# Will this change to a Trainium2 kernel pass its check?

The kernel runs 3 model parts in a row (electra, cnx2, lstm) on the 8 cores of one Trainium2 chip. It is written with Tile and Bass and kept as a source tree under src/, which a build step joins into one file. The check builds it, runs it in the instruction-level simulator with the race detector on, and compares the outputs with a reference. The source before the change passes.

## The change

~~~diff
--- a/src/lstm/chunks.py
+++ b/src/lstm/chunks.py
@@ -12,7 +12,7 @@
         return self.rows == BATCH
     def tile(self, kit, name):
         return kit.tile(f"{name}{self.q}")
-CHUNKS = [Chunk(q, first, steps) for q, (first, steps) in enumerate(((0, 4), (4, 4), (8, 2), (10, 1), (11, 1)))]
-LANDING = (0, 1, 0, 2, 1)
+CHUNKS = [Chunk(q, first, steps) for q, (first, steps) in enumerate(((0, 4), (4, 4), (8, 3), (11, 1)))]
+LANDING = (0, 1, 0, 2)
 PIECES = sorted({c.piece for c in CHUNKS})
 
--- a/src/lstm/leave.py
+++ b/src/lstm/leave.py
@@ -7,9 +7,11 @@
 def total(kit, psum, ex, c):
     nc, parts, y2 = kit.nc, c.parts(kit), c.tile(kit, "y2_")
     ps = psum.tile([P, 512], F32, name="y2_ps", tag="one")
+    out = ps[0 : c.rows, 0:CELLS]
+    nc.tensor.matmul(out, lhsT=kit.tile(f"pick{c.piece}")[:], rhs=kit.norm8[:, 2, :], start=True, stop=False)
     for r in range(8):
-        nc.tensor.matmul(ps[0 : c.rows, 0:CELLS], lhsT=tables.columns_of(kit, c.piece, r), rhs=parts[:, r * CELLS : (r + 1) * CELLS], start=r == 0, stop=r == 7)
-    nc.vector.tensor_tensor(y2[:], ps[0 : c.rows, 0:CELLS], c.tile(kit, "base")[:], ALU.add)
+        nc.tensor.matmul(out, lhsT=tables.columns_of(kit, c.piece, r), rhs=parts[:, r * CELLS : (r + 1) * CELLS], start=False, stop=r == 7)
+    nc.vector.tensor_tensor(y2[:], out, c.tile(kit, "o_in")[:], ALU.add)
     ex.gather((landing(kit, c), y2[:], "R (g i) c -> S (R i) (g c)", dict(i=c.piece)))
 def store(kit, c):
     kit.store(kit.outs[2][c.start : c.start + c.rows, :], landing(kit, c))
--- a/src/lstm/mlp.py
+++ b/src/lstm/mlp.py
@@ -9,18 +9,16 @@
         for k in range(K):
             nc.tensor.matmul(out, lhsT=kit.w_mup[:, k, m * P : (m + 1) * P], rhs=h[:, :, k, :], start=k == 0, stop=k == K - 1)
         nc.scalar.activation(hid[:, m, :], ps[:, 0 : c.rows], ACT.Relu, bias=kit.l_col("b_mup", m), scale=1.0)
-def down(kit, psum, ex, c):
-    (narrow if c.narrow else wide)(kit, psum, ex, c)
-def wide(kit, psum, ex, c):
+def down(kit, psum, ex, c, n):
     nc, hid, part = kit.nc, c.tile(kit, "m_hid"), c.tile(kit, "part_out")
-    for n in range(DIM // WIDTH):
-        ps = psum.tile([P, 512], F32, name="mdown_ps", tag="one")
-        for k in range(KH):
-            nc.tensor.matmul(ps[0 : c.rows, :], lhsT=hid[:, k, :], rhs=kit.w_mdown[:, k, n * WIDTH : (n + 1) * WIDTH], start=k == 0, stop=k == KH - 1)
-        copy = nc.vector.tensor_copy if n % 2 else nc.scalar.copy
-        copy(part[0 : c.rows, n * WIDTH : (n + 1) * WIDTH], ps[0 : c.rows, :])
-    ex.scatter((c.parts(kit), part[0 : c.rows, :], "R (S i) c -> S (R i) c", dict(i=c.piece)))
-def narrow(kit, psum, ex, c):
+    ps = psum.tile([P, 512], F32, name="mdown_ps", tag="one")
+    for k in range(KH):
+        nc.tensor.matmul(ps[0 : c.rows, :], lhsT=hid[:, k, :], rhs=kit.w_mdown[:, k, n * WIDTH : (n + 1) * WIDTH], start=k == 0, stop=k == KH - 1)
+    copy = nc.vector.tensor_copy if n % 2 else nc.scalar.copy
+    copy(part[0 : c.rows, n * WIDTH : (n + 1) * WIDTH], ps[0 : c.rows, :])
+    if n == THIRDS - 1:
+        ex.scatter((c.parts(kit), part[0 : c.rows, :], "R (S i) c -> S (R i) c", dict(i=c.piece)))
+def down_at_once(kit, psum, ex, c):
     nc, hid, part = kit.nc, c.tile(kit, "m_hid"), c.tile(kit, "part_out")
     rows, half = slice(0, THIRDS * BATCH), WIDTH // 2
     for i in range(2):
--- a/src/lstm/norm.py
+++ b/src/lstm/norm.py
@@ -16,7 +16,6 @@
     mid, h = tile("n_mid", CELLS), c.tile(kit, "normed")[:]
     nc.vector.scalar_tensor_tensor(mid, v[:], both[:, 0:1], vectors[:, 0, :], ALU.subtract, ALU.mult)
     nc.vector.scalar_tensor_tensor(h, mid, var, vectors[:, 1, :], ALU.mult, ALU.add)
-    nc.vector.tensor_tensor(c.tile(kit, "base")[:], v[:], vectors[:, 2, :], ALU.add)
 def turned(kit, psum, ex, c):
     nc, n, h, out = kit.nc, c.rows, c.tile(kit, "normed"), c.tile(kit, "hT_out")
     ident = kit.ident[0:n, 0:n]
--- a/src/lstm/pipeline.py
+++ b/src/lstm/pipeline.py
@@ -5,12 +5,12 @@
 GAPS = {
     0: [("fill", 1, 0), ("load", 0)], 1: [("fill", 1, 1), ("load", 1)], 2: [("fill", 2, 0), ("load", 2)], 3: [("fill", 2, 1), ("load", 3)],
     4: [("project", 0), ("load", 4)], 5: [("fill", 3, 0), ("norm", 0), ("load", 5)], 6: [("turn", 0), ("fill", 3, 1), ("load", 6)],
-    7: [("up", 0), ("old", 1, 0)], 8: [("project", 1), ("old", 1, 1)], 9: [("down", 0), ("norm", 1), ("old", 0, 0)],
-    10: [("turn", 1), ("project", 2), ("total", 0), ("old", 0, 1)], 11: [("up", 1), ("project", 3), ("norm", 2)],
+    7: [("up", 0), ("old", 1, 0)], 8: [("project", 1), ("down", 0, 0), ("old", 1, 1)], 9: [("down", 0, 1), ("norm", 1), ("old", 0, 0)],
+    10: [("turn", 1), ("down", 0, 2), ("old", 0, 1)], 11: [("project", 2), ("up", 1)],
 }
 TAIL = [
-    ("turn", 2), ("down", 1), ("norm", 3), ("project", 4), ("store", 0), ("turn", 3), ("up", 2), ("total", 1), ("norm", 4), ("down", 2), ("up", 3),
-    ("down", 3), ("store", 1), ("turn", 4), ("total", 2), ("total", 3), ("store", 2), ("up", 4), ("down", 4), ("total", 4), ("store", 3), ("store", 4),
+    ("norm", 2), ("project", 3), ("down", 1, 0), ("turn", 2), ("down", 1, 1), ("norm", 3), ("down", 1, 2), ("turn", 3), ("up", 2), ("total", 0), ("store", 0),
+    ("down", 2, 0), ("down", 2, 1), ("down", 2, 2), ("up", 3), ("down", 3), ("total", 1), ("store", 1), ("total", 2), ("total", 3), ("store", 2), ("store", 3),
 ]
 class Pipeline:
     def __init__(self, kit, work, psum, ex, stream):
@@ -36,8 +36,8 @@
         norm.turned(self.kit, self.psum, self.ex, CHUNKS[q])
     def up(self, q):
         mlp.up(self.kit, self.psum, CHUNKS[q])
-    def down(self, q):
-        mlp.down(self.kit, self.psum, self.ex, CHUNKS[q])
+    def down(self, q, *third):
+        (mlp.down if third else mlp.down_at_once)(self.kit, self.psum, self.ex, CHUNKS[q], *third)
     def total(self, q):
         leave.total(self.kit, self.psum, self.ex, CHUNKS[q])
     def store(self, q):
--- a/src/lstm/plan.py
+++ b/src/lstm/plan.py
@@ -18,12 +18,12 @@
         Buffer("l_b_o", [1, CELLS], BF, "start", "tail"),
         Buffer("w_mup", [P, K, HID], BF, "enter", "tail"),
         Buffer("w_mdown", [P, KH, DIM], BF, "enter", "tail"),
-        Buffer("norm8", [8, 3, CELLS], BF, "start", "conv1"),
+        Buffer("norm8", [8, 3, CELLS], BF, "start", "tail"),
     ]
     for n in PIECES:
         out += [
-            Buffer(f"pick{n}", [8, 8 * n], BF, "conv1", "conv1"),
-            Buffer(f"vectors{n}", [8 * n, 3, CELLS], BF, "conv1", "tail"),
+            Buffer(f"pick{n}", [8, 8 * n], BF, "conv1", "tail"),
+            Buffer(f"vectors{n}", [8 * n, 2, CELLS], BF, "conv1", "tail"),
             Buffer(f"spread{n}", [8 * n, 15 * n], BF, "conv1", "tail"),
             Buffer(f"mean{n}", [8 * n, 8 * n], F32, "conv1", "tail"),
         ]
@@ -35,7 +35,6 @@
             Buffer(f"o_out{q}", [P, CELLS], F32, "steps", "tail"),
             Buffer(f"normed{q}", [c.rows, CELLS], BF, "steps", "tail"),
             Buffer(f"o_in{q}", [c.rows, CELLS], F32, "start", "tail"),
-            Buffer(f"base{q}", [c.rows, CELLS], F32, "steps", "tail"),
             Buffer(f"y2_{q}", [c.rows, CELLS], BF, "steps", "tail"),
             Buffer(f"hT_out{q}", [P, K, c.piece], BF, "steps", "tail"),
             Buffer(f"hT_in{q}", [P, 8, K, c.piece], BF, "start", "tail"),
--- a/src/lstm/project.py
+++ b/src/lstm/project.py
@@ -1,32 +1,20 @@
-from src.common.kit import ALU, F32, P
+from src.common.kit import F32, P
 from src.lstm.config import BATCH, CELLS, K, THIRDS, state_column
 def run(kit, psum, ex, c):
-    (narrow if c.narrow else wide)(kit, psum, ex, c)
-def state(kit, step, k):
-    col = state_column(k)
-    return kit.trail[:, step, col : col + BATCH]
-def wide(kit, psum, ex, c):
-    out = c.tile(kit, "o_out")[0 : c.rows, :]
+    nc, out, x = kit.nc, c.tile(kit, "o_out"), c.tile(kit, "x_cols")
     ps = psum.tile([P, 512], F32, name="proj_ps", tag="one")
-    rows = [ps[st * BATCH : (st + 1) * BATCH, 0:CELLS] for st in range(c.steps)]
-    for st in range(c.steps):
-        kit.nc.tensor.matmul(rows[st], lhsT=kit.ones_row[:, 0:BATCH], rhs=kit.l_b_o[:], start=True, stop=False)
+    width = CELLS // THIRDS if c.narrow else CELLS
+    tiles = [(c.first, slice(j * width, (j + 1) * width)) for j in range(THIRDS)] if c.narrow else [(c.first + st, slice(0, CELLS)) for st in range(c.steps)]
+    band = lambda i: slice(i * BATCH, (i + 1) * BATCH)
+    all_rows = slice(0, len(tiles) * BATCH)
+    for i, (step, cols) in enumerate(tiles):
+        nc.tensor.matmul(ps[band(i), 0:width], lhsT=kit.ones_row[:, 0:BATCH], rhs=kit.l_b_o[:, cols], start=True, stop=False)
+        nc.tensor.matmul(ps[band(i), 0:width], lhsT=kit.ident[all_rows, band(i)], rhs=x[all_rows, 0:width], start=False, stop=False)
     for k in range(K):
-        for st in range(c.steps):
-            kit.nc.tensor.matmul(rows[st], lhsT=state(kit, c.first + st, k), rhs=kit.l_w_o[:, k, :], start=False, stop=k == K - 1)
-    kit.nc.vector.tensor_tensor(out, ps[0 : c.rows, 0:CELLS], c.tile(kit, "x_cols")[0 : c.rows, :], ALU.add)
-    ex.scatter((c.tile(kit, "o_in")[:], out, "R (S i) c -> S (R i) c", dict(i=c.piece)))
-def narrow(kit, psum, ex, c):
-    n = CELLS // THIRDS
-    part, cols = slice(0, THIRDS * BATCH), [slice(j * n, (j + 1) * n) for j in range(THIRDS)]
-    out, x = c.tile(kit, "o_out")[part, 0:n], c.tile(kit, "x_cols")[part, 0:n]
-    ps = psum.tile([P, 512], F32, name="proj_ps", tag="one")
-    rows = [ps[j * BATCH : (j + 1) * BATCH, 0:n] for j in range(THIRDS)]
-    for j in range(THIRDS):
-        kit.nc.tensor.matmul(rows[j], lhsT=kit.ones_row[:, 0:BATCH], rhs=kit.l_b_o[:, cols[j]], start=True, stop=False)
-    for k in range(K):
-        for j in range(THIRDS):
-            kit.nc.tensor.matmul(rows[j], lhsT=state(kit, c.first, k), rhs=kit.l_w_o[:, k, cols[j]], start=False, stop=k == K - 1)
-    kit.nc.vector.tensor_tensor(out, ps[part, 0:n], x, ALU.add)
-    ex.scatter((c.tile(kit, "o_in")[:], out, "R (n S i) c -> S (R i) (n c)", dict(n=THIRDS, i=c.piece)))
+        for i, (step, cols) in enumerate(tiles):
+            at = state_column(k)
+            nc.tensor.matmul(ps[band(i), 0:width], lhsT=kit.trail[:, step, at : at + BATCH], rhs=kit.l_w_o[:, k, cols], start=False, stop=k == K - 1)
+    nc.scalar.copy(out[all_rows, 0:width], ps[all_rows, 0:width])
+    form, sizes = ("R (n S i) c -> S (R i) (n c)", dict(n=THIRDS, i=c.piece)) if c.narrow else ("R (S i) c -> S (R i) c", dict(i=c.piece))
+    ex.scatter((c.tile(kit, "o_in")[:], out[all_rows, 0:width], form, sizes))
 
--- a/src/lstm/tables.py
+++ b/src/lstm/tables.py
@@ -16,12 +16,10 @@
     nc.tensor.transpose(ps[0:8, 0:m], core[0:m, :], ident)
     nc.vector.tensor_copy(kit.tile(f"pick{n}")[:], ps[0:8, 0:m])
 def vectors(kit, psum, n):
-    m, wide = 8 * n, 2 * CELLS
-    for lo in (0, wide):
-        cols = min(3 * CELLS, lo + wide) - lo
-        ps = psum.tile([P, 512], F32, name="norm8_ps", tag="one")
-        kit.nc.tensor.matmul(ps[0:m, 0:cols], lhsT=kit.tile(f"pick{n}")[:], rhs=kit.norm8[:].rearrange("r v c -> r (v c)")[:, lo : lo + cols], start=True, stop=True)
-        kit.nc.scalar.copy(kit.tile(f"vectors{n}")[:].rearrange("p v c -> p (v c)")[:, lo : lo + cols], ps[0:m, 0:cols])
+    m, cols = 8 * n, 2 * CELLS
+    ps = psum.tile([P, 512], F32, name="norm8_ps", tag="one")
+    kit.nc.tensor.matmul(ps[0:m, 0:cols], lhsT=kit.tile(f"pick{n}")[:], rhs=kit.norm8[:, 0:2, :].rearrange("r v c -> r (v c)"), start=True, stop=True)
+    kit.nc.scalar.copy(kit.tile(f"vectors{n}")[:].rearrange("p v c -> p (v c)"), ps[0:m, 0:cols])
 def columns_of(kit, n, r):
     return kit.tile(f"spread{n}")[:, 7 * n - n * r : 15 * n - n * r]
 
--- a/src/schedule.py
+++ b/src/schedule.py
@@ -59,6 +59,7 @@
     ffn.up(kit, psum)
     taps.build(kit, 0, range(3, 6))
     ffn.down(kit, work, psum)
+    stream.run(cnx2_load.rest(kit))
     electra_out.send(kit, ex)
 def second_layer(kit, ex, work, psum, stream):
     nc = kit.nc
@@ -82,7 +83,7 @@
         warm.spin(kit, psum, 6)
         up.run(kit, work, psum, b)
         stream.hold(kit.tile(f"hid{b}")[0:1, 0, 0:16])
-        stream.run(lstm_load.drive(kit, 3) + lstm_load.projection(kit) if b else lstm_load.drive(kit, 0, 1))
+        stream.run(lstm_load.drive(kit, 2, 3) if b else lstm_load.drive(kit, 0, 1))
         down.partial(kit, work, psum, ex, b)
         if b == 0:
             taps.build(kit, 1, range(3, 5))
@@ -100,7 +101,7 @@
                 cnx2_out.turned(kit, ex, half)
         if b == 0:
             stream.hold(kit.u1[0:1, 5, 0:16])
-            stream.run(cnx2_load.rest(kit) + lstm_load.drive(kit, 2))
+            stream.run(lstm_load.projection(kit))
     cnx2_out.rows(kit, psum, ex)
 def third_layer(kit, ex, work, psum, stream):
     psum.use(gates_a=[0, 1], gates_b=[2, 3], one=[4, 5, 6])
~~~

## Review

The diff moves loads, lengthens the lifetimes of norm8 and pick, and merges two chunks into one of three steps, with LANDING shortened to (0, 1, 0, 2). This first look reads src/lstm/plan.py, named by a hunk, to ask which buffers are sized by chunk, which have a life from "start", and how the landing tiles are declared.

~~~text
$ cat -n src/lstm/plan.py | sed -n '1,70p'
1	from src.common.arena import Buffer
2	from src.common.kit import BF, F32, P
3	from src.lstm.chunks import CHUNKS, LANDING, PIECES
4	from src.lstm.config import BATCH, CELLS, DIM, GATES, HID, K, KH, STEPS, TRAIL, WIDE
5	def buffers():
6	    out = [
7	        Buffer("l_rows", [P, P], BF, "start", "mix"),
8	        Buffer("l_cols", [P, P], F32, "start", "tail"),
9	        Buffer("w_back", [P, K, GATES], BF, "start", "steps"),
10	        Buffer("w_in", [P, K, GATES], BF, "start", "steps"),
11	        Buffer("b_in", [1, GATES], BF, "start", "steps"),
12	        Buffer("h0", [BATCH, DIM], BF, "start", "drive"),
13	        Buffer("c0", [BATCH, CELLS], BF, "start", "drive"),
14	        Buffer("h0T", [P, K, BATCH], BF, "start", "steps"),
15	        Buffer("cell", [P, WIDE], F32, "start", "steps"),
16	        Buffer("zone", [P, STEPS * TRAIL], BF, "start", "tail"),
17	        Buffer("l_w_o", [P, K, CELLS], BF, "enter", "tail"),
18	        Buffer("l_b_o", [1, CELLS], BF, "start", "tail"),
19	        Buffer("w_mup", [P, K, HID], BF, "enter", "tail"),
20	        Buffer("w_mdown", [P, KH, DIM], BF, "enter", "tail"),
21	        Buffer("norm8", [8, 3, CELLS], BF, "start", "conv1"),
22	    ]
23	    for n in PIECES:
24	        out += [
25	            Buffer(f"pick{n}", [8, 8 * n], BF, "conv1", "conv1"),
26	            Buffer(f"vectors{n}", [8 * n, 3, CELLS], BF, "conv1", "tail"),
27	            Buffer(f"spread{n}", [8 * n, 15 * n], BF, "conv1", "tail"),
28	            Buffer(f"mean{n}", [8 * n, 8 * n], F32, "conv1", "tail"),
29	        ]
30	    out += [Buffer(f"part_in{i}", [P, DIM], BF, "start", "tail") for i in set(LANDING)]
31	    for c in CHUNKS:
32	        q = c.q
33	        out += [
34	            Buffer(f"x_cols{q}", [P, CELLS], BF, "drive", "tail"),
35	            Buffer(f"o_out{q}", [P, CELLS], F32, "steps", "tail"),
36	            Buffer(f"normed{q}", [c.rows, CELLS], BF, "steps", "tail"),
37	            Buffer(f"o_in{q}", [c.rows, CELLS], F32, "start", "tail"),
38	            Buffer(f"base{q}", [c.rows, CELLS], F32, "steps", "tail"),
39	            Buffer(f"y2_{q}", [c.rows, CELLS], BF, "steps", "tail"),
40	            Buffer(f"hT_out{q}", [P, K, c.piece], BF, "steps", "tail"),
41	            Buffer(f"hT_in{q}", [P, 8, K, c.piece], BF, "start", "tail"),
42	            Buffer(f"m_hid{q}", [P, KH, c.rows], BF, "steps", "tail"),
43	            Buffer(f"part_out{q}", [P, DIM], BF, "steps", "tail"),
44	        ]
45	    return out
~~~

Line 30 declares one part_in buffer per distinct LANDING value, and lines 31 to 44 one set per chunk; o_in, hT_in and part_in live from "start", x_cols from "drive". The diff's LANDING lets chunks 0 and 2 share part_in0. The question is how src/ uses LANDING, parts, landing, the chunk fields and the stage names that the arena accepts.

~~~text
$ grep -rnE 'LANDING|def parts|part_in|landing|PIECES|\.piece|\.narrow|CHUNKS|"enter"|"drive"|"conv1"|lstm_load|cnx2_load' src
src/cnx2/down.py:9:def landing(kit, b):
src/cnx2/down.py:35:        ex.scatter((landing(kit, b)[:, :, half, :], out[:, :, half, :], "R p S a t -> S p R a t"))
src/cnx2/down.py:38:    parts, xb, low, totals = landing(kit, b), kit.tile(f"xb{b}"), kit.tile(f"u{b + 1}"), []
src/cnx2/plan.py:9:        Buffer("u0", [P, 4, WINDOW], BF, "enter", "conv0"),
src/cnx2/plan.py:10:        Buffer("x1_full", [P, KD, WINDOW], F32, "down0", "conv1"),
src/cnx2/plan.py:21:            Buffer(f"c_w_up{b}", [P, KD, HID], BF, "enter" if b else "start", f"up{b}"),
src/cnx2/plan.py:22:            Buffer(f"c_w_down{b}", [P, KH, DIM], BF, "enter" if b else "start", f"down{b}"),
src/cnx2/plan.py:24:            Buffer(f"bl{b}", [P, KD], F32, "enter", f"down{b}"),
src/cnx2/plan.py:25:            Buffer(f"xb{b}", [P, KD, w], F32, "enter" if b == 0 else "conv1", f"down{b}"),
src/schedule.py:9:from src.cnx2 import down, enter, load as cnx2_load, out as cnx2_out, plan as cnx2_plan, taps, up
src/schedule.py:12:from src.lstm import load as lstm_load, plan as lstm_plan, start, tables
src/schedule.py:15:from src.lstm.chunks import CHUNKS, LANDING, PIECES
src/schedule.py:26:        ex.landing("zone", "size_in0", "size_in1", "y1T_in")
src/schedule.py:27:        ex.landing(*[f"part_in{i}" for i in set(LANDING)], *[f"{name}{c.q}" for c in CHUNKS for name in ("o_in", "hT_in")])
src/schedule.py:28:        ex.landing_in_dram("y0_d", [640, 512], BF)
src/schedule.py:29:        ex.landing_in_dram("y1_d", [384, 768], BF)
src/schedule.py:30:        for c in CHUNKS[:-1]:
src/schedule.py:31:            ex.landing_in_dram(f"y2_d{c.q}", [c.rows, DIM], BF)
src/schedule.py:42:    columns = [electra_load.vectors(kit), cnx2_load.vectors(kit), lstm_load.vectors(kit)]
src/schedule.py:44:    everyones, own = lstm_load.small(kit)
src/schedule.py:46:    stream.run(electra_load.own_rows(kit) + electra_load.rest(kit) + cnx2_load.gains(kit) + everyones + lstm_load.back(kit, 0, 1))
src/schedule.py:53:    stream.run(electra_load.last(kit) + cnx2_load.first(kit) + own + lstm_load.back(kit, 2, 3))
src/schedule.py:79:            for n in PIECES:
src/schedule.py:85:        stream.run(lstm_load.drive(kit, 3) + lstm_load.projection(kit) if b else lstm_load.drive(kit, 0, 1))
src/schedule.py:103:            stream.run(cnx2_load.rest(kit) + lstm_load.drive(kit, 2))
src/schedule.py:107:    for c in CHUNKS:
src/schedule.py:108:        stream.run(lstm_load.residual(kit, c))
src/common/arena.py:3:    "start", "qkv", "attend", "mix", "ffn", "enter", "conv0", "up0", "down0", "conv1", "up1", "down1", "leave", "drive", "steps", "tail",
src/common/exchange.py:6:        self.kit, self.count, self.landings, self.cc = kit, sems, [], None
src/common/exchange.py:7:    def landing(self, *names):
src/common/exchange.py:8:        self.landings += [self.kit.sb[name] for name in names]
src/common/exchange.py:9:    def landing_in_dram(self, name, shape, dtype):
src/common/exchange.py:11:        self.landings.append(self.kit.t[name])
src/common/exchange.py:14:        with self.kit.tc.collective(replica_groups=GROUP, shared_outs=[x[:] for x in self.landings], sems=self.count) as cc:
src/lstm/norm.py:4:    nc, v, vectors, n = kit.nc, c.tile(kit, "o_in"), kit.tile(f"vectors{c.piece}"), c.rows
src/lstm/norm.py:11:    nc.tensor.matmul(ps[0:n, 0:2], lhsT=kit.tile(f"mean{c.piece}")[:], rhs=mv, start=True, stop=True)
src/lstm/norm.py:30:        nc.vector.tensor_copy(out[part, 8:12, :], ps[part, P : P + n].rearrange("p (j h i) -> p j h i", h=2, i=c.piece)[:, :, half, :])
src/lstm/mlp.py:8:        out = ps[:, 0 : c.rows].rearrange("p (s i) -> p s i", i=c.piece)
src/lstm/mlp.py:13:    (narrow if c.narrow else wide)(kit, psum, ex, c)
src/lstm/mlp.py:22:    ex.scatter((c.parts(kit), part[0 : c.rows, :], "R (S i) c -> S (R i) c", dict(i=c.piece)))
(82 lines in all)
~~~

LANDING picks the part_in landings at schedule.py line 27, and src/common/arena.py line 3 sets the stage order, with "enter" after "ffn". Of the src/lstm lines printed there, mlp.py line 22 uses c.parts and none uses LANDING; the rest of the output was cut. From the first hunk, src/lstm/chunks.py is read whole: what do piece, narrow, parts and LANDING mean for chunks 0 to 3?

~~~text
$ cat -n src/lstm/chunks.py | sed -n '1,30p'
1	from src.lstm.config import BATCH
2	class Chunk:
3	    def __init__(self, q, first, steps):
4	        self.q, self.first, self.steps = q, first, steps
5	        self.rows = steps * BATCH
6	        self.piece = self.rows // 8
7	        self.start = first * BATCH
8	    def parts(self, kit):
9	        return kit.tile(f"part_in{LANDING[self.q]}")[0 : self.rows, :]
10	    @property
11	    def narrow(self):
12	        return self.rows == BATCH
13	    def tile(self, kit, name):
14	        return kit.tile(f"{name}{self.q}")
15	CHUNKS = [Chunk(q, first, steps) for q, (first, steps) in enumerate(((0, 4), (4, 4), (8, 2), (10, 1), (11, 1)))]
16	LANDING = (0, 1, 0, 2, 1)
17	PIECES = sorted({c.piece for c in CHUNKS})
~~~

This reads src/common/exchange.py, whose landing, scatter and gather are named by schedule.py lines 26 to 31 and by the diff's ex.gather and ex.scatter. The question is whether a remote write into a part_in tile waits for the other cores' earlier reads of the same tile, and which counts of semaphores are set.

~~~text
$ cat -n src/common/exchange.py | sed -n '1,60p'
1	from contextlib import contextmanager
2	from src.common.kit import CORES
3	GROUP = [list(range(CORES))]
4	class Exchange:
5	    def __init__(self, kit, sems):
6	        self.kit, self.count, self.landings, self.cc = kit, sems, [], None
7	    def landing(self, *names):
8	        self.landings += [self.kit.sb[name] for name in names]
9	    def landing_in_dram(self, name, shape, dtype):
10	        self.kit.t[name] = self.kit.nc.dram_tensor(name, shape, dtype)[:, :]
11	        self.landings.append(self.kit.t[name])
12	    @contextmanager
13	    def open(self):
14	        with self.kit.tc.collective(replica_groups=GROUP, shared_outs=[x[:] for x in self.landings], sems=self.count) as cc:
15	            self.cc, self.free = cc, list(cc.sems)
16	            yield
17	    def _send(self, parts, form):
18	        sem, total = self.free.pop(0), 0
19	        for out, src, pattern, *sizes in parts:
20	            total += self.cc.remote_dma_broadcast_einops(out, src, remote_sem=sem, sizes=sizes[0] if sizes else None, **{form: pattern})
21	        self.cc.wait_inc(sem, total, acquire=[part[0] for part in parts])
22	    def gather(self, *parts):
23	        self._send(parts, "repeat")
24	    def scatter(self, *parts):
25	        self._send(parts, "rearrange")
~~~

Lines 5, 6 and 15 of chunks.py give pieces 16, 16, 8, 4, 4 before; exchange.py line 21 passes no block_collective, and no line there names a peer's old readers. Open hazards: part_in0 overwritten by chunk 2's scatter before a remote total(0); weights loaded early over live bytes; piece 12 in the tables; semaphore count. In schedule.py, a hunk file, what stands around the moved loads and the chunks?

~~~text
$ cat -n src/schedule.py | sed -n '18,97p'
18	ENGINES = {getattr(mybir.EngineType, x) for x in ("PE", "Activation", "DVE", "Pool", "SP")}
19	def run(tc, ins, outs):
20	    kit = Kit(tc, ins, outs)
21	    ex = Exchange(kit, 48)
22	    with tc.tile_pool(name="arena", bufs=1) as pool, tc.tile_pool(name="work", bufs=2) as work, tc.tile_pool(name="banks", bufs=1, space=bass.MemoryType.PSUM) as banks:
23	        kit.sb = Arena(pool, consts.buffers() + electra_plan.buffers() + cnx2_plan.buffers() + lstm_plan.buffers())
24	        psum = Banks(banks)
25	        zone.lay_out(kit, heads=HEAD, own=OWN, blocks=KD * MAIN, width=KD * WINDOW, trail=TRAIL)
26	        ex.landing("zone", "size_in0", "size_in1", "y1T_in")
27	        ex.landing(*[f"part_in{i}" for i in set(LANDING)], *[f"{name}{c.q}" for c in CHUNKS for name in ("o_in", "hT_in")])
28	        ex.landing_in_dram("y0_d", [640, 512], BF)
29	        ex.landing_in_dram("y1_d", [384, 768], BF)
30	        for c in CHUNKS[:-1]:
31	            ex.landing_in_dram(f"y2_d{c.q}", [c.rows, DIM], BF)
32	        with ex.open(), tc.manual_schedule(engines=ENGINES):
33	            stream = Stream(kit)
34	            first_layer(kit, ex, work, psum, stream)
35	            second_layer(kit, ex, work, psum, stream)
36	            third_layer(kit, ex, work, psum, stream)
37	def first_layer(kit, ex, work, psum, stream):
38	    stream.run(electra_load.first(kit))
39	    consts.build(kit)
40	    psum.use(one=[0, 1, 2, 3, 4, 5, 6])
41	    warm.spin(kit, psum, 8)
42	    columns = [electra_load.vectors(kit), cnx2_load.vectors(kit), lstm_load.vectors(kit)]
43	    stream.run(columns[0].loads("act"))
44	    everyones, own = lstm_load.small(kit)
45	    stream.run(columns[1].loads("pool") + columns[2].loads("pool"))
46	    stream.run(electra_load.own_rows(kit) + electra_load.rest(kit) + cnx2_load.gains(kit) + everyones + lstm_load.back(kit, 0, 1))
47	    qkv.run(kit, psum)
48	    psum.use(two=[0, 2], mix=[4], low=[6], high=[7])
49	    attention.run(kit, work, psum)
50	    psum.use(one=[0, 1, 2, 3, 4, 5, 6])
51	    mix.send(kit, ex)
52	    stream.hold(kit.mix_in[0:1, 0, 0:16])
53	    stream.run(electra_load.last(kit) + cnx2_load.first(kit) + own + lstm_load.back(kit, 2, 3))
54	    for c in columns[1:]:
55	        c.turn(psum)
56	    taps.build(kit, 0, range(3))
57	    warm.spin(kit, psum, 6)
58	    mix.run(kit, work, psum)
59	    ffn.up(kit, psum)
60	    taps.build(kit, 0, range(3, 6))
61	    ffn.down(kit, work, psum)
62	    electra_out.send(kit, ex)
63	def second_layer(kit, ex, work, psum, stream):
64	    nc = kit.nc
65	    psum.use(one=[0, 1, 2], sum=[3, 6], two=[4], small=[6])
66	    enter.run(kit, psum)
67	    conv = Conv(kit, psum, 0)
68	    for half in HALVES:
69	        conv.run(half)
70	    for b in range(BLOCKS):
71	        send(kit, work, psum, ex, b, conv)
72	        if b == 0:
73	            enter.residual(kit, 0, kit.taken0, 0, WINDOW, masked=True)
74	            taps.build(kit, 1, range(2))
75	            taps.build(kit, 1, range(2, 3), nc.scalar)
76	        else:
77	            down.keep_full(kit, 0, totals)
78	            enter.residual(kit, 1, [kit.x1_full[:, a, :] for a in range(KD)], HALO, MAIN)
79	            for n in PIECES:
80	                tables.build(kit, work, psum, n)
81	                tables.vectors(kit, psum, n)
82	        warm.spin(kit, psum, 6)
83	        up.run(kit, work, psum, b)
84	        stream.hold(kit.tile(f"hid{b}")[0:1, 0, 0:16])
85	        stream.run(lstm_load.drive(kit, 3) + lstm_load.projection(kit) if b else lstm_load.drive(kit, 0, 1))
86	        down.partial(kit, work, psum, ex, b)
87	        if b == 0:
88	            taps.build(kit, 1, range(3, 5))
89	            taps.build(kit, 1, range(5, 6), nc.scalar)
90	            conv = Conv(kit, psum, 1)
91	        else:
92	            start.run(kit, psum)
93	            for k in range(KIN):
94	                gates.add_up(kit, k)
95	        warm.spin(kit, psum, 7)
96	        for half, totals in down.reduce(kit, psum, b):
97	            if b == 0:
~~~

The moved cnx2_load.rest stands after ffn.down (line 61) and before electra_out.send (line 62); no hold precedes it there. Lines 30 and 31 give every chunk but the last a DRAM landing. From the hunk in src/lstm/leave.py: which landing do total and store use for each chunk, and does total's gather or the store order a later scatter into part_in0?

~~~text
$ cat -n src/lstm/leave.py | sed -n '1,30p'
1	from src.common.kit import ALU, F32, P
2	from src.lstm import tables
3	from src.lstm.chunks import CHUNKS
4	from src.lstm.config import CELLS, DIM
5	def landing(kit, c):
6	    return kit.y1T_in[0 : c.rows].rearrange("p r a t -> p (r a t)")[:, 0:DIM] if c is CHUNKS[-1] else c.tile(kit, "y2_d")
7	def total(kit, psum, ex, c):
8	    nc, parts, y2 = kit.nc, c.parts(kit), c.tile(kit, "y2_")
9	    ps = psum.tile([P, 512], F32, name="y2_ps", tag="one")
10	    for r in range(8):
11	        nc.tensor.matmul(ps[0 : c.rows, 0:CELLS], lhsT=tables.columns_of(kit, c.piece, r), rhs=parts[:, r * CELLS : (r + 1) * CELLS], start=r == 0, stop=r == 7)
12	    nc.vector.tensor_tensor(y2[:], ps[0 : c.rows, 0:CELLS], c.tile(kit, "base")[:], ALU.add)
13	    ex.gather((landing(kit, c), y2[:], "R (g i) c -> S (R i) (g c)", dict(i=c.piece)))
14	def store(kit, c):
15	    kit.store(kit.outs[2][c.start : c.start + c.rows, :], landing(kit, c))
~~~

leave.py lines 6, 13 and 15 show total(q) gathering into y2_d{q} for chunks 0 to 2 and store reading it back; line 11 makes the tensor engine the reader of part_in there. Whether a sender of chunk 2 waits for every total(0) may depend on where wait_inc of exchange.py line 21 blocks. Where does lib/concourse define the collective, its engine and its acquire list?

~~~text
$ grep -rnE 'def (wait_inc|remote_dma_broadcast_einops|collective|_acquire|manual_schedule)|acquire=|acquire:|shared_outs' lib/concourse
(library or docs, not printed)
~~~

The hits were cut at 40 and show quad_alltoall.py line 747 with a wait_inc of its own, while tc.collective's own definition was not shown, so the engine that blocks stays open. What do the docs say of wait_inc, acquire and the engine that holds the wait?

~~~text
$ grep -rnE 'wait_inc|acquire|shared_outs|remote_dma_broadcast' docs
(library or docs, not printed)
~~~

A guard may be the queue: TAIL places store(0) ahead of down(2, 2). Which engine runs kit.store and the streams, and how does the arena place tiles?

~~~text
$ grep -rnE 'def (store|load|run|hold|tile|__init__|place)|dma|queue|engine|nc\.(sync|gpsimd|scalar)|offset|last|first|size|live|STAGES|pool\.' src/common
src/common/kit.py:10:    def __init__(self, tc, ins, outs):
src/common/kit.py:23:            self._pid = self.nc.sync.partition_id()
src/common/kit.py:25:    def store(self, out, src):
src/common/kit.py:26:        self.nc.sync.dma_start(out=out, in_=src, max_dma_last_dim=STORE)
src/common/kit.py:27:    def tile(self, name):
src/common/arena.py:2:STAGES = (
src/common/arena.py:8:    def __init__(self, name, shape, dtype, born, dies):
src/common/arena.py:10:        self.born, self.dies = STAGES.index(born), STAGES.index(dies)
src/common/arena.py:11:        size = mybir.dt.size(dtype)
src/common/arena.py:13:            size *= d
src/common/arena.py:14:        self.size, self.offset = -(-size // ALIGN) * ALIGN, None
src/common/arena.py:15:def place(buffers):
src/common/arena.py:19:        for other in sorted(placed, key=lambda o: o.offset):
src/common/arena.py:21:            if together and at < other.offset + other.size and other.offset < at + b.size:
src/common/arena.py:22:                at = other.offset + other.size
src/common/arena.py:23:        b.offset = at
src/common/arena.py:25:    return max(b.offset + b.size for b in buffers)
src/common/arena.py:28:    orders = (lambda b: -b.size, lambda b: -life(b) * b.size, lambda b: (-life(b), -b.size), lambda b: (b.born, -b.size), lambda b: (-b.dies, -b.size))
src/common/arena.py:29:    keys = [lambda b, key=key: (life(b) < len(STAGES) - 1, key(b)) for key in orders]
src/common/arena.py:32:    need = max(sum(b.size for b in buffers if b.born <= s <= b.dies) for s in range(len(STAGES)))
src/common/arena.py:36:    def __init__(self, pool, plans):
src/common/arena.py:44:            self.tiles[name] = self.pool.tile(b.shape, b.dtype, name=name, offset=b.offset)
src/common/stream.py:3:    def __init__(self, kit):
src/common/stream.py:6:    def load(self, queue, tile, parts):
src/common/stream.py:7:        if queue == "pool":
src/common/stream.py:9:                self.kit.nc.gpsimd.dma_start(out=dst, in_=src)
src/common/stream.py:11:        tc, engine = self.kit.tc, {"sp": self.kit.nc.sync, "act": self.kit.nc.scalar}[queue]
src/common/stream.py:16:                engine.dma_start(out=dst, in_=src).then_inc(sem, 16)
src/common/stream.py:17:    def hold(self, sign):
src/common/stream.py:18:        self.kit.nc.sync.dma_start(out=self.kit.held[:], in_=sign)
src/common/stream.py:19:    def run(self, loads):
src/common/stream.py:20:        for queue, tile, parts in loads:
src/common/stream.py:21:            self.load(queue, tile, parts)
src/common/psum.py:5:    def __init__(self, pool):
src/common/psum.py:10:    def tile(self, shape, dtype, name, tag):
src/common/psum.py:12:        first = ring[self.turn[tag] % len(ring)]
src/common/psum.py:14:        size = mybir.dt.size(dtype)
src/common/psum.py:15:        assert shape[1] * size % BANK == 0
src/common/psum.py:16:        return self.pool.tile(shape, dtype, name=name, offset=first * BANK)
src/common/consts.py:20:    nc.scalar.activation(kit.spare[:], kit.half[0:1, :], ACT.Exp)
(54 lines in all)
~~~

kit.py line 26 puts store on nc.sync, and arena.py line 44 gives each tile a Tile offset; the stream has pool, sp and act queues. So store(0) stands on another queue than the einops sends that docs place on nc.gpsimd. What remains is whether wait_inc itself holds gpsimd: which lines of lib/concourse say where its wait lands?

~~~text
$ grep -rnE '(wait_inc|acquire).*(engine|gpsimd|Pool|consumer|block|reader|first use)|(engine|gpsimd|Pool|consumer|block|reader).*(wait_inc|acquire)|def wait_inc|class \w*Collective|def collective\b' lib/concourse
(library or docs, not printed)
~~~

The result pointed to lib/concourse/tile.py line 603 for the collective's context, line 653 on slots, line 727 for wait_inc and line 745 on the marker's default. For the part_in0 race, does the default wait_inc hold the gpsimd queue, so that chunk 2's sends follow the arrival of every total(0), or does it wait only at users of the acquired tile?

~~~text
$ cat -n lib/concourse/tile.py | sed -n '727,806p'
(library or docs, not printed)
~~~

Lines 745 to 754 answer: on a collective's own semaphore that is not a kept one, a wait_inc without block_collective runs no instruction of its own, and exchange.py line 21 passes no block_collective. The part_in0 hazard thus stays open. Piece 12 is new, with 96 rows: does src/lstm/tables.py, from its hunk, build pick, spread and mean for it?

~~~text
$ cat -n src/lstm/tables.py | sed -n '1,30p'
1	from src.common.kit import ALU, AX, BF, F32, P
2	from src.lstm.config import CELLS
3	def build(kit, work, psum, n):
4	    nc, m = kit.nc, 8 * n
5	    ident = kit.ident[0:m, 0:m]
6	    same = work.tile([P, 16], F32, name="same_row")
7	    nc.vector.tensor_reduce(same[0:m, 0:n], ident.rearrange("p (r i) -> p i r", i=n), axis=AX.X, op=ALU.add)
8	    mean, spread = kit.tile(f"mean{n}"), kit.tile(f"spread{n}")
9	    nc.vector.tensor_scalar(mean[:].rearrange("p (r i) -> p r i", i=n), same[0:m, 0:n].unsqueeze(1).to_broadcast([m, 8, n]), 0.125, None, ALU.mult)
10	    nc.gpsimd.memset(spread[:], 0.0)
11	    nc.vector.tensor_copy(spread[:, 7 * n : 8 * n], same[0:m, 0:n])
12	    summed, core = work.tile([P, 8], F32, name="core_sum"), work.tile([P, 8], BF, name="same_core")
13	    nc.vector.tensor_reduce(summed[0:m, :], ident.rearrange("p (r i) -> p r i", i=n), axis=AX.X, op=ALU.add)
14	    nc.vector.tensor_copy(core[0:m, :], summed[0:m, :])
15	    ps = psum.tile([P, 1024], BF, name="turn_ps", tag="one")
16	    nc.tensor.transpose(ps[0:8, 0:m], core[0:m, :], ident)
17	    nc.vector.tensor_copy(kit.tile(f"pick{n}")[:], ps[0:8, 0:m])
18	def vectors(kit, psum, n):
19	    m, wide = 8 * n, 2 * CELLS
20	    for lo in (0, wide):
21	        cols = min(3 * CELLS, lo + wide) - lo
22	        ps = psum.tile([P, 512], F32, name="norm8_ps", tag="one")
23	        kit.nc.tensor.matmul(ps[0:m, 0:cols], lhsT=kit.tile(f"pick{n}")[:], rhs=kit.norm8[:].rearrange("r v c -> r (v c)")[:, lo : lo + cols], start=True, stop=True)
24	        kit.nc.scalar.copy(kit.tile(f"vectors{n}")[:].rearrange("p v c -> p (v c)")[:, lo : lo + cols], ps[0:m, 0:cols])
25	def columns_of(kit, n, r):
26	    return kit.tile(f"spread{n}")[:, 7 * n - n * r : 15 * n - n * r]
~~~

tables.py lines 4 to 17 answer: the slices follow n and m = 8 * n or span the fixed 8 cores, the work tile of 16 columns holds n = 12, and line 26 puts the ones at columns n*r to n*r + n, so piece 12 builds. Arena placement, the early weight load and the psum ring were not followed to their ends and stay open. Does the check report two unordered accesses to part_in0?

## Verdict

1. The change merges steps 8 to 10 into chunk 2, splits down into thirds for chunks 0 to 2, moves total(0) from gap 10 into TAIL behind turn(2), turn(3) and up(2), calls cnx2_load.rest and lstm_load.projection earlier and adds norm8 inside total.
2. LANDING gives chunks 0 and 2 the same part_in0 (chunks.py 8-9, plan.py 30). total(0) reads it by matmul (leave.py 11); the scatter of down(2) on another core overwrites it.
3. Before, total(0) preceded turn(2) on the tensor engine. A sender of down(2) needed turn(2) data from every core, so likely each core had read part_in0 by then.
4. Now turn(2) and turn(3) precede total(0) in TAIL, so their arrival proves nothing about total(0). A fast core can send down(2, 2) while a slow core still has to read part_in0.
5. The gather of total(0) gives no guard: exchange.py 21 calls wait_inc without block_collective, and by tile.py 745-754 such a call, on a collective's own semaphore that is not a kept one, runs no instruction of its own. store(0), which reads y2_d0, is on nc.sync (kit.py 26), while the sends are documented on nc.gpsimd. A core's own total(0) is ordered with its own send, but not that of a peer.
6. Piece 12 closes by tables.py 4-17 and 26. Fewer chunks need fewer sends from the 48 slots (schedule.py 21).
7. Open and weighed lower: arena placement, the moved weight load ahead of electra_out.send, psum turns. The race in 4 weighs most: data race.

Forecast: data race.

## The check

~~~text
tile_stack_electra_cnx2_lstm.py: 45 modules, 1204 lines
E   concourse.bass_interp.WorkerRaceCondition: Worker process crashed during simulation: 1 (exit code 1), 2 (exit code 1), 3 (exit code 1), 4 (exit code 1), 5 (exit code 1), 6 (exit code 1), 7 (exit code 1), 8 (exit code 1)
E   Worker 1 raised bass_rust.RaceCondition: Multi-core race on part_in0_107: prior op issued by core 0, current op issued by core 7 (detected on core 0)
E   WRITE(part_in0_107) without proper synchronization with prior op READ(part_in0_107) which is core 0 PE instruction #3822, but this WRITE is only synchronized with core 0 PE instructions through #3727.
E   Prior Instruction I-3286 :  PE Matmult wait:S[DMAHOSTGEN3_88]>=176 out=[dt.float32@y2_ps_3284_set:[[512, 128], [1, 192]]] in=[dt.bfloat16@part_in0_107_set:[[1536, 128], [1, 192]], dt.bfloat16@spread16_1248_set+112:[[240, 128], [1, 128]]] start_tensor_calc=False stop_tensor_calc=False tile_size=(128, 128) tile_position=(0, 0) ldweights=False  layer=timed_kernel
E   Current Instruction I-3314 :  PL RemoteDMABroadcastHostgenTriggerAnt wait:S[Activation_88]>=140 out=[dt.bfloat16@part_in0_107_set:[[1536, 96], [1, 1536]]] in=[dt.bfloat16@part_out2_3298_set:[[1536, 96], [1, 1536]]] contiguous_bytes=3072 remote_sem=139 remote_sem_name=collective_38_88 local_sem_update=SyncUpdate(sync_type='semaphore', id=173, ant_name='DMAHOSTGEN0_88', update_mode='sem-add-imm', update_value=16, update_reg=None) src_stride_d=3145728 src_stride_i=262144 src_stride_j=0 dst_stride_s=3145728 dst_stride_i=262144 dst_stride_j=0 dim_i=12 dim_j=1 dst_shared=False cce=0 cce_dtype=0 replica_group_size=8 port_peer_only=False  layer=timed_kernel
E   Prior READ AP: PhysicalAccessPattern(ap=[[1536, 128], [1, 192]], offset=0, dtype=dt.bfloat16, dynamic_ap_info=None, memref='part_in0_107', memsetref='part_in0_107_set', shape_register=None, bass_ap=None)
E   Current WRITE AP: PhysicalAccessPattern(ap=[[1536, 12], [1, 1536]], offset=129024, dtype=dt.bfloat16, dynamic_ap_info=None, memref='part_in0_107', memsetref='part_in0_107_set', shape_register=None, bass_ap=None)
E   Shadow view of prior READ:2214
E   Shadow view of current WRITE:2323
E   Prior Instruction Traceback:
E     File "test_sim_stack_electra_cnx2_lstm.py", line 1161, in test_tile_stack_electra_cnx2_lstm
E       _rtest()
E     File "test_sim_stack_electra_cnx2_lstm.py", line 867, in test_tile_stack_electra_cnx2_lstm
E       _ret = tile_stack_electra_cnx2_lstm_kernel(tc, ins, outs)
E     File "src/main.py:6, in tile_stack_electra_cnx2_lstm_kernel
E       schedule__run(tc, ins, outs)
E     File "src/schedule.py:36, in schedule__run
E       schedule__third_layer(kit, ex, work, psum, stream)
E     File "src/schedule.py:110, in schedule__third_layer
E       lstm_pipeline__Pipeline(kit, work, psum, ex, stream).run()
E     File "src/lstm/pipeline.py:53, in run
E       self.emit(lstm_pipeline__TAIL)
E     File "src/lstm/pipeline.py:56, in emit
E       getattr(self, name)(*args)
E     File "src/lstm/pipeline.py:42, in total
E       lstm_leave__total(self.kit, self.psum, self.ex, lstm_chunks__CHUNKS[q])
E     File "src/lstm/leave.py:13, in lstm_leave__total
E       nc.tensor.matmul(out, lhsT=lstm_tables__columns_of(kit, c.piece, r), rhs=parts[:, r * lstm_config__CELLS : (r + 1) * lstm_config__CELLS], start=False, stop=r == 7)
E   Current Instruction Traceback:
E     File "test_sim_stack_electra_cnx2_lstm.py", line 1161, in test_tile_stack_electra_cnx2_lstm
E       _rtest()
E     File "test_sim_stack_electra_cnx2_lstm.py", line 867, in test_tile_stack_electra_cnx2_lstm
E       _ret = tile_stack_electra_cnx2_lstm_kernel(tc, ins, outs)
E     File "src/main.py:6, in tile_stack_electra_cnx2_lstm_kernel
E       schedule__run(tc, ins, outs)
E     File "src/schedule.py:36, in schedule__run
E       schedule__third_layer(kit, ex, work, psum, stream)
E     File "src/schedule.py:110, in schedule__third_layer
E       lstm_pipeline__Pipeline(kit, work, psum, ex, stream).run()
E     File "src/lstm/pipeline.py:53, in run
...
E       trigger = self.tc.nc.gpsimd.remote_dma_broadcast_einops(
E     File "concourse/bass.py", line 830, in remote_dma_broadcast_einops
E   (The other workers' errors are in this exception's `raised`, and on stderr.)
1 failed
~~~

## Finding the cause

The run reports a race on part_in0: the total of leave.py line 13 on core 0 reads, a TAIL send from core 7 writes. The other workers' errors were cut from that output. Do their messages in check.log name part_in0 alone, or a second tile as well?

~~~text
$ grep -rnE 'race on|raised |SemaphoreRace|without proper' check.log
35:bass_rust.RaceCondition: Multi-core race on part_in0_107: prior op issued by core 7, current op issued by core 0 (detected on core 7)
113:bass_rust.RaceCondition: Multi-core race on part_in0_107: prior op issued by core 5, current op issued by core 0 (detected on core 5)
191:bass_rust.RaceCondition: Multi-core race on part_in0_107: prior op issued by core 3, current op issued by core 0 (detected on core 3)
269:bass_rust.RaceCondition: Multi-core race on part_in0_107: prior op issued by core 0, current op issued by core 7 (detected on core 0)
347:bass_rust.RaceCondition: Multi-core race on part_in0_107: prior op issued by core 1, current op issued by core 0 (detected on core 1)
425:bass_rust.RaceCondition: Multi-core race on part_in0_107: prior op issued by core 4, current op issued by core 0 (detected on core 4)
503:bass_rust.RaceCondition: Multi-core race on part_in0_107: prior op issued by core 2, current op issued by core 0 (detected on core 2)
581:bass_rust.RaceCondition: Multi-core race on part_in0_107: prior op issued by core 6, current op issued by core 0 (detected on core 6)
658:E   Worker 1 raised bass_rust.RaceCondition: Multi-core race on part_in0_107: prior op issued by core 0, current op issued by core 7 (detected on core 0)
659:E   WRITE(part_in0_107) without proper synchronization with prior op READ(part_in0_107) which is core 0 PE instruction #3822, but this WRITE is only synchronized with core 0 PE instructions through #3727.
~~~

The pipeline's TAIL, named by the traceback at pipeline.py lines 53 to 56, sets total(0) behind turn(2). This look asks how emit and run order GAPS and TAIL, so that a place for total(0) ahead of turn(2) can be chosen.

~~~text
$ cat -n src/lstm/pipeline.py | sed -n '1,60p'
1	from src.common import warm
2	from src.lstm import gates, leave, load, mlp, norm, project, step
3	from src.lstm.chunks import CHUNKS
4	from src.lstm.config import FILL, STEPS
5	GAPS = {
6	    0: [("fill", 1, 0), ("load", 0)], 1: [("fill", 1, 1), ("load", 1)], 2: [("fill", 2, 0), ("load", 2)], 3: [("fill", 2, 1), ("load", 3)],
7	    4: [("project", 0), ("load", 4)], 5: [("fill", 3, 0), ("norm", 0), ("load", 5)], 6: [("turn", 0), ("fill", 3, 1), ("load", 6)],
8	    7: [("up", 0), ("old", 1, 0)], 8: [("project", 1), ("down", 0, 0), ("old", 1, 1)], 9: [("down", 0, 1), ("norm", 1), ("old", 0, 0)],
9	    10: [("turn", 1), ("down", 0, 2), ("old", 0, 1)], 11: [("project", 2), ("up", 1)],
10	}
11	TAIL = [
12	    ("norm", 2), ("project", 3), ("down", 1, 0), ("turn", 2), ("down", 1, 1), ("norm", 3), ("down", 1, 2), ("turn", 3), ("up", 2), ("total", 0), ("store", 0),
13	    ("down", 2, 0), ("down", 2, 1), ("down", 2, 2), ("up", 3), ("down", 3), ("total", 1), ("store", 1), ("total", 2), ("total", 3), ("store", 2), ("store", 3),
14	]
15	class Pipeline:
16	    def __init__(self, kit, work, psum, ex, stream):
17	        self.kit, self.work, self.psum, self.ex, self.stream = kit, work, psum, ex, stream
18	        self.gates, self.done = {}, 0
19	    def fill(self, q, g):
20	        if q not in self.gates:
21	            self.gates[q] = gates.open_fill(self.psum)
22	        gates.fill(self.kit, self.gates[q], q, g)
23	    def old(self, i, half):
24	        out, src = self.kit.outs[i], (self.kit.y0_d, self.kit.y1_d)[i]
25	        rows = out.shape[0] // 2
26	        self.stream.hold(self.kit.trail[0:1, self.done - 1, 32:48])
27	        self.kit.store(out[half * rows : (half + 1) * rows, :], src[half * rows : (half + 1) * rows, :])
28	    def load(self, i):
29	        self.stream.hold(self.kit.trail[0:1, self.done - 1, 32:48])
30	        self.stream.run([load.feed_forward(self.kit)[i]])
31	    def project(self, q):
32	        project.run(self.kit, self.psum, self.ex, CHUNKS[q])
33	    def norm(self, q):
34	        norm.run(self.kit, self.work, self.psum, CHUNKS[q])
35	    def turn(self, q):
36	        norm.turned(self.kit, self.psum, self.ex, CHUNKS[q])
37	    def up(self, q):
38	        mlp.up(self.kit, self.psum, CHUNKS[q])
39	    def down(self, q, *third):
40	        (mlp.down if third else mlp.down_at_once)(self.kit, self.psum, self.ex, CHUNKS[q], *third)
41	    def total(self, q):
42	        leave.total(self.kit, self.psum, self.ex, CHUNKS[q])
43	    def store(self, q):
44	        leave.store(self.kit, CHUNKS[q])
45	    def run(self):
46	        warm.spin(self.kit, self.psum, 10)
47	        for g in range(2):
48	            self.fill(0, g)
49	        for i in range(STEPS):
50	            step.run(self.kit, self.work, self.ex, self.gates[i // FILL], i)
51	            self.done = i + 1
52	            self.emit(GAPS[i])
53	        self.emit(TAIL)
54	    def emit(self, items):
55	        for name, *args in items:
56	            getattr(self, name)(*args)
~~~

The cure relies on turn(2) carrying an order from every core's tensor engine to the sender of down(2, 2). From the norm.py hunk, the question is whether turned transposes on the tensor engine after total(0) would have read, and gathers that result to all cores.

~~~text
$ cat -n src/lstm/norm.py | sed -n '1,36p'
1	from src.common.kit import ALU, BF, F32, P
2	from src.lstm.config import CELLS, EPS, GROUP
3	def run(kit, work, psum, c):
4	    nc, v, vectors, n = kit.nc, c.tile(kit, "o_in"), kit.tile(f"vectors{c.piece}"), c.rows
5	    tile = lambda name, m: work.tile([P, m], F32, name=name)[0:n, :]
6	    six, mv, both, var = tile("n_stats", 6), tile("n_mv", 2), tile("n_both", 2), tile("n_var", 1)
7	    nc.vector.bn_stats(six, v[:])
8	    nc.vector.bn_aggr(mv, six)
9	    nc.vector.scalar_tensor_tensor(mv[:, 1:2], mv[:, 0:1], mv[:, 0:1], mv[:, 1:2], ALU.mult, ALU.add)
10	    ps = psum.tile([P, 512], F32, name="n_ps", tag="one")
11	    nc.tensor.matmul(ps[0:n, 0:2], lhsT=kit.tile(f"mean{c.piece}")[:], rhs=mv, start=True, stop=True)
12	    nc.vector.tensor_copy(both, ps[0:n, 0:2])
13	    nc.vector.scalar_tensor_tensor(var, both[:, 0:1], both[:, 0:1], both[:, 1:2], ALU.mult, ALU.subtract)
14	    nc.vector.tensor_scalar(var, var, -1.0, EPS, ALU.mult, ALU.add)
15	    nc.gpsimd.tensor_tensor(var, var, kit.minus_half[0:n, :], ALU.pow)
16	    mid, h = tile("n_mid", CELLS), c.tile(kit, "normed")[:]
17	    nc.vector.scalar_tensor_tensor(mid, v[:], both[:, 0:1], vectors[:, 0, :], ALU.subtract, ALU.mult)
18	    nc.vector.scalar_tensor_tensor(h, mid, var, vectors[:, 1, :], ALU.mult, ALU.add)
19	def turned(kit, psum, ex, c):
20	    nc, n, h, out = kit.nc, c.rows, c.tile(kit, "normed"), c.tile(kit, "hT_out")
21	    ident = kit.ident[0:n, 0:n]
22	    ps = psum.tile([P, 1024], BF, name="turn_ps", tag="one")
23	    nc.tensor.transpose(ps[:, 0:n], h[:, 0:P], ident)
24	    for half in range(2):
25	        nc.tensor.transpose(ps[half * GROUP : (half + 1) * GROUP, P : P + n], h[:, P:CELLS], ident)
26	    nc.vector.tensor_copy(out[:, 0:8, :].rearrange("p r i -> p (r i)"), ps[:, 0:n])
27	    for half in range(2):
28	        part = slice(half * GROUP, (half + 1) * GROUP)
29	        nc.vector.tensor_copy(out[part, 8:12, :], ps[part, P : P + n].rearrange("p (j h i) -> p j h i", h=2, i=c.piece)[:, :, half, :])
30	    ex.gather((c.tile(kit, "hT_in")[:], out[:], "R p k i -> S p R k i"))
~~~

check.log lines 35 to 659 name part_in0 alone in every message shown, so no second tile was reported. pipeline.py lines 53 to 56 emit TAIL in its written order, and norm.py lines 23 to 30 transpose on the tensor engine, copy on the vector engine and gather hT_in to all cores. Does total(0) ahead of turn(2) remove the reported race?

The message names part_in0: on core 0 tensor-engine instruction 3822, the matmul of total(0) (leave.py line 13), reads it, while the broadcast of 96 rows from part_out2 on core 7 writes it, ordered only behind tensor-engine instruction 3727. LANDING in chunks.py gives chunks 0 and 2 one landing. The sender of down(2, 2) knows a peer's progress through hT_in2, gathered by turn(2) (norm.py lines 23 to 30). The change moved total(0) from gap 10 to a place behind turn(2) and turn(3) in TAIL (pipeline.py line 12), so that gather no longer follows the read. wait_inc in exchange.py line 21 asks for no blocking wait. Putting total(0) ahead of turn(2) makes the transposes of turn(2) follow the read on the tensor engine.

~~~diff
--- a/src/lstm/pipeline.py
+++ b/src/lstm/pipeline.py
@@ -9,7 +9,7 @@
     10: [("turn", 1), ("down", 0, 2), ("old", 0, 1)], 11: [("project", 2), ("up", 1)],
 }
 TAIL = [
-    ("norm", 2), ("project", 3), ("down", 1, 0), ("turn", 2), ("down", 1, 1), ("norm", 3), ("down", 1, 2), ("turn", 3), ("up", 2), ("total", 0), ("store", 0),
+    ("norm", 2), ("project", 3), ("down", 1, 0), ("total", 0), ("turn", 2), ("down", 1, 1), ("norm", 3), ("down", 1, 2), ("turn", 3), ("up", 2), ("store", 0),
     ("down", 2, 0), ("down", 2, 1), ("down", 2, 2), ("up", 3), ("down", 3), ("total", 1), ("store", 1), ("total", 2), ("total", 3), ("store", 2), ("store", 3),
 ]
 class Pipeline:
~~~

The check likely passes: turn(2) from every core follows that core's total(0), and up(2) on the sender waits for all of hT_in2 before down(2, 2) writes part_in0. Chunk 2 keeps its three steps and the thirds of down stay. A hidden further fault is possible but not indicated.

~~~text
tile_stack_electra_cnx2_lstm.py: 45 modules, 1204 lines
Relative error of output 0 in the simulator: 3.222e-03
Relative error of output 1 in the simulator: 4.461e-03
Relative error of output 2 in the simulator: 5.401e-03
1 passed
~~~

## Why

LANDING in src/lstm/chunks.py gives chunks 0 and 2 one tile, part_in0. In src/lstm/pipeline.py the change put total(0), which reads part_in0, behind turn(2). The hT_in2 gather of turn(2), on which other cores' down(2, 2) depends through up(2), then no longer showed that a peer had finished that read. The first run raised RaceCondition: core 7's broadcast wrote part_in0, synchronized with core 0's PE only through #3727, while the read was #3822. Moving total(0) alone ahead of turn(2) let the next run pass; as it also went ahead of turn(3), the runs do not isolate the gather of turn(2). Before the change and in the version that passed, each total whose part_in tile a later chunk wrote again preceded that chunk's turn; in the failing order total(0) followed turn(2).

Read before the verdict: src/lstm/plan.py:1-70, src/lstm/chunks.py:1-30, src/common/exchange.py:1-60, src/schedule.py:18-97, src/lstm/leave.py:1-30, lib/concourse/tile.py:727-806, src/lstm/tables.py:1-30.
